# Will this change to a Trainium2 kernel pass its check?

The kernel runs 3 model parts in a row (dcn, ernie, nllbd) on the 8 cores of one Trainium2 chip. It is written with Tile and Bass and kept as a source tree under src/, which a build step joins into one file. The check builds it, runs it in the instruction-level simulator with the race detector on, and compares the outputs with a reference. The source before the change passes.

## The change

~~~diff
--- a/src/plan.py
+++ b/src/plan.py
@@ -6,26 +6,26 @@
 from src.nllbd import plan as nllbd
 LONG = [
     ("dcn.in", 0, 8), ("dcn.c0", 8, 13), ("dcn.d1", 12, 22), ("dcn.d2", 21, 36), ("dcn.c1", 25, 36),
-    ("dcn.d3", 35, 40), ("dcn.c2", 39, 52), ("ernie.norm", 51, 63), ("nllbd.mem", 60, 66), ("ernie.qkv.a", 63, 72),
-    ("ernie.attn.a", 69, 75), ("ernie.o.a", 72, 78), ("ernie.x1.a", 75, 86), ("ernie.up.a", 83, 97),
-    ("ernie.down.a", 94, 99), ("ernie.out.a", 96, 106), ("nllbd.in", 103, 121), ("nllbd.qkv", 118, 124),
-    ("nllbd.attn", 121, 129), ("nllbd.o", 126, 135), ("nllbd.cq", 132, 149), ("nllbd.cattn", 146, 156),
-    ("nllbd.co", 153, 162), ("nllbd.up", 159, 175), ("nllbd.down", 172, 177), ("nllbd.out", 174, 180),
-    ("end", 180, 180),
+    ("dcn.d3", 35, 40), ("dcn.c2", 39, 52), ("ernie.norm", 51, 63), ("nllbd.mem", 60, 66), ("ernie.qkv.a", 63, 71),
+    ("ernie.attn.a", 68, 74), ("ernie.o.a", 71, 77), ("ernie.x1.a", 74, 85), ("ernie.up.a", 82, 95),
+    ("ernie.down.a", 92, 98), ("ernie.out.a", 95, 105), ("nllbd.in", 102, 121), ("nllbd.qkv", 118, 123),
+    ("nllbd.attn", 120, 128), ("nllbd.o", 125, 134), ("nllbd.cq", 131, 149), ("nllbd.cattn", 146, 155),
+    ("nllbd.co", 152, 161), ("nllbd.up", 158, 173), ("nllbd.down", 170, 176), ("nllbd.out", 173, 179),
+    ("end", 178, 179),
 ]
 NORMS = [
-    ("ernie.x1.b", 100, 134), ("ernie.x1.c", 131, 180),
+    ("ernie.x1.b", 99, 133), ("ernie.x1.c", 130, 179),
 ]
 ENDS = [
-    ("ernie.out.b", 155, 170), ("ernie.out.c", 167, 183), ("end.fill", 180, 180),
+    ("ernie.out.b", 154, 169), ("ernie.out.c", 166, 181), ("end.fill", 178, 179),
 ]
 ATTENTION = [
-    ("ernie.attn.e", 72, 86), ("ernie.attn.b", 83, 97), ("ernie.o.b", 94, 109), ("ernie.attn.c", 106, 130),
-    ("ernie.o.c", 127, 180),
+    ("ernie.attn.e", 71, 85), ("ernie.attn.b", 82, 96), ("ernie.o.b", 93, 108), ("ernie.attn.c", 105, 129),
+    ("ernie.o.c", 126, 179),
 ]
 LIGHT = [
-    ("ernie.qkv.e", 63, 75), ("ernie.qkv.b", 72, 86), ("ernie.qkv.c", 83, 109), ("nllbd.ckv", 106, 123),
-    ("ernie.up.b", 120, 147), ("ernie.down.b", 144, 158), ("ernie.up.c", 155, 165), ("ernie.down.c", 162, 180),
+    ("ernie.qkv.e", 63, 74), ("ernie.qkv.b", 71, 85), ("ernie.qkv.c", 82, 108), ("nllbd.ckv", 105, 123),
+    ("ernie.up.b", 120, 147), ("ernie.down.b", 144, 157), ("ernie.up.c", 154, 164), ("ernie.down.c", 161, 179),
 ]
 STAGES = [Stage(*s, chain) for chain, stages in enumerate((LONG, NORMS, ENDS, ATTENTION, LIGHT)) for s in stages]
 FIRST, LAST = "dcn.in", "end"
~~~

## Review

The diff alters the ranges of the stages in LONG, NORMS, ENDS, ATTENTION and LIGHT of src/plan.py, and nothing else. This look reads the whole of that file to find what becomes of the two numbers of a Stage and where Stage comes from.

~~~text
$ cat -n src/plan.py | sed -n '1,70p'
1	from dataclasses import replace
2	from src.common import consts
3	from src.common.arena import Stage
4	from src.dcn import plan as dcn
5	from src.ernie import plan as ernie
6	from src.nllbd import plan as nllbd
7	LONG = [
8	    ("dcn.in", 0, 8), ("dcn.c0", 8, 13), ("dcn.d1", 12, 22), ("dcn.d2", 21, 36), ("dcn.c1", 25, 36),
9	    ("dcn.d3", 35, 40), ("dcn.c2", 39, 52), ("ernie.norm", 51, 63), ("nllbd.mem", 60, 66), ("ernie.qkv.a", 63, 72),
10	    ("ernie.attn.a", 69, 75), ("ernie.o.a", 72, 78), ("ernie.x1.a", 75, 86), ("ernie.up.a", 83, 97),
11	    ("ernie.down.a", 94, 99), ("ernie.out.a", 96, 106), ("nllbd.in", 103, 121), ("nllbd.qkv", 118, 124),
12	    ("nllbd.attn", 121, 129), ("nllbd.o", 126, 135), ("nllbd.cq", 132, 149), ("nllbd.cattn", 146, 156),
13	    ("nllbd.co", 153, 162), ("nllbd.up", 159, 175), ("nllbd.down", 172, 177), ("nllbd.out", 174, 180),
14	    ("end", 180, 180),
15	]
16	NORMS = [
17	    ("ernie.x1.b", 100, 134), ("ernie.x1.c", 131, 180),
18	]
19	ENDS = [
20	    ("ernie.out.b", 155, 170), ("ernie.out.c", 167, 183), ("end.fill", 180, 180),
21	]
22	ATTENTION = [
23	    ("ernie.attn.e", 72, 86), ("ernie.attn.b", 83, 97), ("ernie.o.b", 94, 109), ("ernie.attn.c", 106, 130),
24	    ("ernie.o.c", 127, 180),
25	]
26	LIGHT = [
27	    ("ernie.qkv.e", 63, 75), ("ernie.qkv.b", 72, 86), ("ernie.qkv.c", 83, 109), ("nllbd.ckv", 106, 123),
28	    ("ernie.up.b", 120, 147), ("ernie.down.b", 144, 158), ("ernie.up.c", 155, 165), ("ernie.down.c", 162, 180),
29	]
30	STAGES = [Stage(*s, chain) for chain, stages in enumerate((LONG, NORMS, ENDS, ATTENTION, LIGHT)) for s in stages]
31	FIRST, LAST = "dcn.in", "end"
32	GROUPS = [*dcn.GROUPS, *ernie.GROUPS, *nllbd.GROUPS]
33	LANDING = "dcn.in"
34	LANDINGS = [s.name for s in (*dcn.landings(LANDING), *ernie.landings(LANDING), *nllbd.landings(LANDING))]
35	def slots():
36	    shared = [*consts.slots(FIRST, LAST, "ernie.qkv.c", "ernie.norm"), *(slot for group in GROUPS for slot in group.slots())]
37	    return shared + dcn.slots() + dcn.landings(LANDING) + ernie.slots() + ernie.landings(LANDING) + nllbd.slots() + nllbd.landings(LANDING)
38	def loads():
39	    d, e, n = dcn.loads(), ernie.loads(), nllbd.loads()
40	    held = lambda event, *groups: [replace(load, after=event) for group in groups for load in group]
41	    return [
42	        *d["c0"], *d["cols"],
43	        *held("dcn.x", d["d1"][:1]), *d["d1"][1:], *d["d2"][:1], *d["c1"], *d["two"], *d["d2"][1:], *d["d3"], *d["rows"][:1], *d["c2"], *d["rows"][1:],
44	        *e["cols"], *e["rope"], *n["vectors"][:1], *n["vectors"][2:], *e["heads"], *n["memory"],
45	        *held("ernie.hT.all.a.1", e["out"], n["vectors"][1:2], e["up"], e["down"]),
46	        *held("ernie.h2T.all.a", n["narrow"], n["out"]),
47	        *held("nllbd.in", n["mlp"]),
48	    ]
~~~

Lines 7 to 31 show that each tuple becomes a Stage(name, two numbers, chain) and that Stage comes from src/common/arena.py (line 3). The look at that file is to find what the two numbers decide: order of waits, memory placement, or both.

~~~text
$ cat -n src/common/arena.py | sed -n '1,80p'
1	from dataclasses import dataclass
2	from src.common.dims import BANK, BANKS, P, size_of
3	ALIGN = 32
4	MARGINS = ((16.0, 20.0), (12.0, 15.0), (8.0, 15.0), (5.0, 12.0), (1.0, 10.0))
5	@dataclass(frozen=True)
6	class Stage:
7	    name: str
8	    start: float
9	    end: float
10	    chain: int = 0
11	@dataclass(frozen=True)
12	class Slot:
13	    name: str
14	    shape: tuple
15	    dtype: object
16	    born: str
17	    dies: str
18	    copies: int = 1
19	    @property
20	    def stride(self) -> int:
21	        n = size_of(self.dtype)
22	        for d in self.shape[1:]:
23	            n *= d
24	        return -(-n // ALIGN) * ALIGN
25	    @property
26	    def nbytes(self) -> int:
27	        return self.stride * self.copies
28	def place(slots: list[Slot], stages: list[Stage], margins=MARGINS[-1]) -> tuple[dict[str, int], int]:
29	    near, far = margins
30	    at = {s.name: (i, s) for i, s in enumerate(stages)}
31	    life = {}
32	    for s in slots:
33	        (a, born), (b, dies) = at[s.born], at[s.dies]
34	        assert s.name not in life and born.start <= dies.end, s.name
35	        life[s.name] = (a, born, b, dies)
36	    def before(x, y) -> bool:
37	        (_, _, end, dies), (start, born, _, _) = x, y
38	        if dies.chain == born.chain:
39	            return end < start and dies.end + near <= born.start
40	        return dies.end + far <= born.start
41	    def apart(x, y) -> bool:
42	        return before(x, y) or before(y, x)
43	    done: list[tuple[int, int, tuple]] = []
44	    offsets = {}
45	    for slot in sorted(slots, key=lambda s: (-s.nbytes, life[s.name][0], life[s.name][2])):
46	        mine = life[slot.name]
47	        busy = sorted((lo, hi) for lo, hi, other in done if not apart(mine, other))
48	        start = 0
49	        for lo, hi in busy:
50	            if start + slot.nbytes <= lo:
51	                break
52	            start = max(start, hi)
53	        offsets[slot.name] = start
54	        done.append((start, start + slot.nbytes, mine))
55	    return offsets, max(hi for _, hi, _ in done)
56	class Ring:
57	    def __init__(self, arena: "Arena", first: int, count: int, more: tuple = ()):
58	        assert first + count <= BANKS
59	        self.arena, self.banks, self.count, self.turn = arena, [*range(first, first + count), *more], count + len(more), 0
60	    def next(self, shape, dtype, name: str = "ps"):
61	        nbytes = size_of(dtype)
62	        for d in shape[1:]:
63	            nbytes *= d
64	        wide = -(-nbytes // BANK)
65	        if self.turn % self.count + wide > self.count:
66	            self.turn = 0
67	        bank = self.banks[self.turn % self.count]
68	        self.turn = (self.turn + wide) % self.count
69	        return self.arena.bank(bank, shape, dtype, name)
70	class Arena:
71	    def __init__(self, sbuf, psum, slots: list[Slot], stages: list[Stage], limit: int):
72	        self.sbuf, self.psum = sbuf, psum
73	        self.slots = {s.name: s for s in slots}
74	        for margins in MARGINS:
75	            self.offsets, self.total = place(slots, stages, margins)
76	            if self.total <= limit:
77	                break
78	        assert self.total <= limit, f"the plan takes {self.total} bytes of a partition, {limit} are there"
79	        self.tiles: dict[tuple[str, int], object] = {}
80	        self.bank_of: dict[str, int] = {}
~~~

Lines 28 to 55 show that the numbers decide which slots may share bytes (same chain: earlier index and dies.end + near; other chains: dies.end + far), and lines 74 to 78 pick the first margins that fit the limit. This look is to find how Arena turns shared offsets into tiles and whether a later tile waits for the earlier one.

~~~text
$ cat -n src/common/arena.py | sed -n '79,140p'
79	        self.tiles: dict[tuple[str, int], object] = {}
80	        self.bank_of: dict[str, int] = {}
81	    def sb(self, name: str, copy: int = 0):
82	        slot = self.slots[name]
83	        copy %= slot.copies
84	        if (name, copy) not in self.tiles:
85	            offset = self.offsets[name] + copy * slot.stride
86	            tile = self.sbuf.tile(list(slot.shape), slot.dtype, offset=offset, name=f"{name.replace('.', '_')}_{copy}")
87	            self.tiles[name, copy] = tile
88	        return self.tiles[name, copy]
89	    def bank(self, bank: int, shape, dtype, name: str):
90	        assert shape[0] <= P
91	        tile = self.psum.tile(list(shape), dtype, offset=bank * BANK, name=name)
92	        self.bank_of[tile[:].tensor.name] = bank
93	        return tile
94	    def ring(self, first: int, count: int, more: tuple = ()) -> Ring:
95	        return Ring(self, first, count, more)
~~~

Lines 81 to 88 show that a tile is made at the first sb() of its name with an explicit offset; they do not show whether it waits. This look finds where Arena, STAGES and plan.slots are used in src/, to learn the pool kind and where the limit is passed.

~~~text
$ grep -rnE 'Arena\(|STAGES|plan\.(slots|loads|FIRST|LAST)|tile_pool|limit|\.stage\(|priority|manual|release|no_sync|tile_critical|ctx\.schedule|\.at\(' src
src/schedule.py:29:    with tc.sbuf_pool(name="sbuf", bufs=1) as sbuf, tc.psum_pool(name="psum", bufs=1) as psum, tc.manual_schedule():
src/schedule.py:30:        kit = Kit(tc, ins, outs, sbuf, psum, plan.STAGES, plan.slots(), plan.loads())
src/schedule.py:141:    yield from kit.stage(name, groups)
src/common/kit.py:16:        self.arena = Arena(sbuf, psum, slots, stages, SBUF_LIMIT)
src/common/arena.py:71:    def __init__(self, sbuf, psum, slots: list[Slot], stages: list[Stage], limit: int):
src/common/arena.py:76:            if self.total <= limit:
src/common/arena.py:78:        assert self.total <= limit, f"the plan takes {self.total} bytes of a partition, {limit} are there"
src/common/stream.py:30:        with kit.tc.tile_critical(name=load.slot.replace(".", "_"), done={(sem, 16 * len(parts)): [tile]}):
src/common/stream.py:36:            kit.tc.add_manual_dep(section, self.seen[load.after], sync, reason="load held back for an exchange")
src/common/exchange.py:46:            kit.tc.add_manual_dep(fence.ins, inst.ins.name, sync, reason="sends behind a landed exchange")
src/common/pipeline.py:17:        with self.kit.tc.tile_critical(name=name, done=done):
src/plan.py:30:STAGES = [Stage(*s, chain) for chain, stages in enumerate((LONG, NORMS, ENDS, ATTENTION, LIGHT)) for s in stages]
~~~

The grep shows pools with bufs=1 under manual_schedule at src/schedule.py:29-30 and the limit at kit.py:16. Hazards to settle: (1) total above the limit; (2) a shared slot whose new tile is emitted before the old tile's last use; (3) a cyclic wait from the new sharing. What emission order does schedule.py set?

~~~text
$ cat -n src/schedule.py | sed -n '1,80p'
1	from src import plan
2	from src.common import consts, exchange, outputs
3	from src.common.dims import D, SHARE
4	from src.common.kit import Kit
5	from src.common.mm import warm
6	from src.common.vectors import Vectors
7	from src.common.model import PE, POOL
8	from src.common.norms import root
9	from src.common.weave import AFTER, Chain, weave
10	from src.dcn import cross, deep, pairs, tail
11	from src.dcn import enter as dcn_enter
12	from src.ernie import attention, mlp, oproj, qkv, rope
13	from src.ernie import enter as ernie_enter
14	from src.ernie import leave as ernie_leave
15	from src.ernie.config import A, B, C, QUERIES
16	from src.nllbd import attend, columns, memory, narrow
17	from src.nllbd import enter as nllbd_enter
18	from src.nllbd import leave as nllbd_leave
19	from src.nllbd import mlp as nllbd_mlp
20	OUTPUTS = {"out0": (4, SHARE), "out1.a": (1, SHARE // 2), "out1.e": (1, SHARE // 2), "out1.b": (1, SHARE), "out1.c": (1, SHARE)}
21	EXCHANGES = {
22	    "ernie.hT.all.a.0": 6.5, "ernie.hT.all.a.1": 8.0, "ernie.osum.in.a": 6.0, "ernie.h2T.all.a": 5.2, "ernie.part.in.a": 5.2,
23	    "nllbd.in": 5.5, "nllbd.part.in.o": 4.8, "nllbd.x.all.o": 4.8, "nllbd.part.in.co": 4.8, "nllbd.x.all.co": 4.8,
24	    "nllbd.part.in.down": 4.4,
25	}
26	LATE = {"ernie.part.in.b": 8.0, "ernie.part.in.c": 6.5}
27	SENT = ("ernie.hT.all.a.1", "ernie.h2T.all.a")
28	def run(tc, ins, outs) -> None:
29	    with tc.sbuf_pool(name="sbuf", bufs=1) as sbuf, tc.psum_pool(name="psum", bufs=1) as psum, tc.manual_schedule():
30	        kit = Kit(tc, ins, outs, sbuf, psum, plan.STAGES, plan.slots(), plan.loads())
31	        kit.vec = Vectors(kit, plan.GROUPS)
32	        landings = {name: kit.sb(name)[:] for name in plan.LANDINGS}
33	        landings |= {name: outputs.landing(kit, name, *sizes) for name, sizes in OUTPUTS.items()}
34	        with exchange.opened(kit, landings) as kit.net:
35	            dcn(kit)
36	            kit.exchanges, kit.late, kit.sent, kit.outputs = EXCHANGES, LATE, SENT, make_outputs(kit)
37	            weave(kit, chains(kit))
38	            kit.enter("end.fill")
39	            kit.outputs["out1.c"].finish(fence=True)
40	            nllbd_leave.finish(kit)
41	        kit.enter("end")
42	        print("LOG", kit.model.free[PE], [(n, round(t, 1)) for n, t in kit.log])
43	def make_outputs(kit) -> dict:
44	    y0, ya, yb, yc = (kit.sb(name) for name in ("dcn.y", "ernie.y.a", "ernie.y.b", "ernie.y.c"))
45	    half, out = SHARE // 2, lambda name, *args, **more: outputs.Output(kit, name, *args, **more)
46	    every = [
47	        out("out0", y0[:], 0, 0, blocks=4, pieces=4),
48	        out("out1.a", ya[:], 1, 0, part=(1, 2)),
49	        out("out1.e", yb[:half, :], 1, 0, part=(0, 2)),
50	        out("out1.b", yb[half:, :], 1, 1),
51	        out("out1.c", yc[:], 1, 2),
52	    ]
53	    return {o.name: o for o in every}
54	def dcn(kit) -> None:
55	    consts.make(kit)
56	    dcn_enter.load(kit)
57	    kit.enter("dcn.in")
58	    warm(kit, 60)
59	    turns = kit.ring(2, 4)
60	    dcn_enter.turned(kit, turns, 0)
61	    kit.enter("dcn.c0")
62	    tiles = cross.start(kit, kit.ring(0, 2))
63	    dcn_enter.turned(kit, turns, 1)
64	    dcn_enter.own_channels(kit)
65	    kit.vec.turn("dcn.cols", kit.ring(6, 1))
66	    cross.run(kit, 0, tiles)
67	    kit.enter("dcn.d1")
68	    deep.first(kit, kit.ring(2, 4))
69	    kit.net.swapped("dcn.x1T.other", "dcn.h1T.other.0", "dcn.h1T.other.1")
70	    kit.enter("dcn.d2")
71	    sums = deep.start_second(kit, kit.ring(2, 2))
72	    kit.enter("dcn.c1")
73	    cross.run(kit, 1, pairs.banks(kit.ring(0, 2), 4))
74	    deep.second(kit, sums)
75	    kit.enter("dcn.d3")
76	    sums = deep.last(kit, kit.ring(4, 4))
77	    kit.net.swapped("dcn.x2T.other", "dcn.sum.in")
78	    kit.enter("dcn.c2")
79	    root(kit, kit.sb("fence")[:1, 1:2], 1)
80	    tail.cross(kit, kit.ring(0, 4))
~~~

The first part of src/schedule.py sets up the Kit from the stages at lines 29 to 30. This look reads lines 81 to 160, to find how the chains of stages are interleaved.

~~~text
$ cat -n src/schedule.py | sed -n '81,160p'
81	    tail.total(kit, sums)
82	    tail.norm(kit)
83	    rope.double(kit)
84	    warm(kit, 40)
85	    kit.vec.turn("ernie.cols", kit.ring(3, 1), kit.nc.scalar.copy)
86	    kit.model.reset()
87	    tail.finish(kit, sums)
88	def long_chain(kit):
89	    high, stage, landed = kit.ring(6, 2), kit.stage, kit.net.landed
90	    y0, y1a = kit.outputs["out0"], kit.outputs["out1.a"]
91	    kit.hooks = {
92	        "ernie.hT.all.a.1": [lambda: ernie_enter.gather(kit, "b")],
93	        "ernie.osum.in.a": [lambda: ernie_enter.gather(kit, "c")],
94	        "ernie.h2T.all.a": [lambda: y0.send(2)],
95	        "nllbd.in": [lambda: y0.send(1)],
96	        "nllbd.x.all.o": [y0.send, y1a.send, y1a.own, y0.finish, y1a.finish],
97	    }
98	    yield from in_warm_bank(kit, "ernie.norm", ernie_enter.run(kit, kit.ring(0, 4)))
99	    yield from rope.tables(kit, kit.ring(2, 2))
100	    yield PE, 0.2
101	    kit.vec.turn("nllbd.turned", kit.ring(7, 1))
102	    yield from stage("nllbd.mem", memory.turned(kit, kit.ring(0, 2)))
103	    wide = kit.ring(6, 2, more=(0, 1, 2))
104	    yield from stage("ernie.qkv.a", qkv.run(kit, wide, QUERIES["a"], early=True))
105	    yield from stage("ernie.attn.a", attention.attend(kit, "a", (0,), high, high, high))
106	    yield from stage("ernie.o.a", oproj.run(kit, high, A))
107	    yield from stage("ernie.x1.a", oproj.norm(kit, high, A))
108	    yield PE, 0.2
109	    kit.vec.turn("nllbd.norms", high)
110	    yield from stage("ernie.up.a", mlp.up(kit, high, A))
111	    yield from stage("ernie.down.a", mlp.down(kit, high, A))
112	    y0.own()
113	    yield from stage("ernie.out.a", ernie_leave.run(kit, high, A))
114	    yield from stage("nllbd.in", nllbd_enter.send(kit))
115	    halves, stats = yield from nllbd_enter.begin(kit)
116	    yield from narrow.norm(kit, high, halves, stats, "a")
117	    yield from columns.start(kit)
118	    yield from stage("nllbd.qkv", narrow.qkv(kit, high))
119	    yield from stage("nllbd.attn", attend.own(kit, high))
120	    yield from stage("nllbd.o", residual(kit, high, "o"))
121	    yield from stage("nllbd.cq", narrow.norm(kit, high, *columns.gathered(kit, "o"), "c"))
122	    yield from narrow.cross_q(kit, high)
123	    yield AFTER, "nllbd.ckv"
124	    yield from stage("nllbd.cattn", attend.cross(kit, high))
125	    yield from stage("nllbd.co", residual(kit, high, "co"))
126	    yield from stage("nllbd.up", narrow.norm(kit, high, *columns.gathered(kit, "co"), "m"))
127	    yield from nllbd_mlp.up(kit, high)
128	    yield from stage("nllbd.down", nllbd_mlp.down(kit, high))
129	    ps = yield from columns.bias(kit, high, "down")
130	    yield from stage("nllbd.out", nllbd_leave.run(kit, ps))
131	def residual(kit, ring, name: str):
132	    ps = yield from columns.bias(kit, ring, name)
133	    yield from columns.add(kit, ps, name, kit.sb("nllbd.x")[:])
134	    yield from columns.gather(kit, name)
135	def chains(kit) -> list[Chain]:
136	    some, attends, light = kit.ring(5, 1), kit.ring(0, 3), kit.ring(3, 2)
137	    every = (norm_chain(kit, some), long_chain(kit), end_chain(kit, some), attention_chain(kit, attends), light_chain(kit, light))
138	    return [Chain(rank, groups) for rank, groups in enumerate(every)]
139	def in_warm_bank(kit, name: str, groups):
140	    kit.warm_bank_taken = True
141	    yield from kit.stage(name, groups)
142	    kit.warm_bank_taken = False
143	def norm_chain(kit, ring):
144	    for c in (B, C):
145	        yield from kit.net.landed(f"ernie.osum.in.{c.name}")
146	        yield from in_warm_bank(kit, f"ernie.x1.{c.name}", oproj.norm(kit, ring, c))
147	def end_chain(kit, ring):
148	    landed = kit.net.landed
149	    yield AFTER, "ernie.x1.c"
150	    yield from landed("ernie.part.in.b")
151	    yield from in_warm_bank(kit, "ernie.out.b", ernie_leave.run(kit, ring, B))
152	    for name in ("out1.e", "out1.b"):
153	        yield POOL, 0.1
154	        kit.outputs[name].send()
155	        kit.outputs[name].own()
156	    yield from landed("ernie.part.in.c")
157	    yield from in_warm_bank(kit, "ernie.out.c", ernie_leave.run(kit, ring, C))
158	    yield POOL, 0.1
159	    kit.outputs["out1.c"].send()
160	    kit.outputs["out1.c"].own()
~~~

Lines 28 to 160 hand five chains to weave(), two of them defined further down; the yields AFTER printed so far name "nllbd.ckv" and "ernie.x1.c", and kit.stage/enter name the stages. kit.py:16 passes the limit to Arena. Does Kit use a stage's start or end for anything besides place?

~~~text
$ cat -n src/common/kit.py | sed -n '1,80p'
1	from src.common.arena import Arena
2	from src.common.model import Model, Timed
3	from src.common.pipeline import Pipeline
4	from src.common.stream import Stream
5	SBUF_LIMIT = 207 * 1024
6	def whole(tensor):
7	    return tensor[tuple(slice(None) for _ in tensor.shape)]
8	class Kit:
9	    def __init__(self, tc, ins, outs, sbuf, psum, stages, slots, loads):
10	        self.model = Model()
11	        self.tc, self.nc = tc, Timed(tc.nc, self.model)
12	        self.ins = {name: whole(t) for name, t in ins.items()}
13	        self.outs = [whole(t) for t in outs]
14	        self.stages = {s.name for s in stages}
15	        self.entered: set[str] = set()
16	        self.arena = Arena(sbuf, psum, slots, stages, SBUF_LIMIT)
17	        self.model.bank_of = self.arena.bank_of
18	        self.warm_bank_taken = False
19	        self.flags: set[str] = set()
20	        self.stream, self.pipeline = Stream(self, loads), Pipeline(self)
21	        self.sb, self.ring = self.arena.sb, self.arena.ring
22	        self.exchanges: dict[str, float] = {}
23	        self.late: dict[str, float] = {}
24	        self.sent: tuple = ()
25	        self.hooks: dict[str, list] = {}
26	        self.log: list[tuple[str, float]] = []
27	        self.rank = self.tc.nc.sync.partition_id()
28	        self.parity = self.rank % 2
29	        self.rank_dve = self.tc.nc.vector.partition_id()
30	        self.parity_dve = self.rank_dve % 2
31	        self.net = None
32	        self.vec = None
33	    def enter(self, stage: str) -> None:
34	        assert stage in self.stages, stage
35	        self.entered.add(stage)
36	        self.log.append((stage, self.model.now))
37	        self.stream.pump()
38	    def stage(self, name: str, groups):
39	        self.enter(name)
40	        yield from groups
41	        self.flags.add(name)
42	        self.log.append((name + ".end", self.model.now))
43	    def born(self, slot: str) -> bool:
44	        return self.arena.slots[slot].born in self.entered
45	    def event(self, name: str, inst=None) -> None:
46	        self.stream.event(name, inst)
~~~

No emission times are printed so far. The new sharing between chains at margins (1, 10) is: dies ernie.up.a with born ernie.attn.c or nllbd.ckv; dies ernie.qkv.c or ernie.o.b with born nllbd.qkv; dies nllbd.o with born ernie.down.b. Which slots in src/ die or are born at those stages?

~~~text
$ grep -rnE '"(ernie\.)?(up\.a|qkv\.c|o\.b|attn\.c|qkv|nllbd\.qkv|nllbd\.ckv|ernie\.x1\.c|nllbd\.in)"|Slot\(.*(up|qkv|attn|\.o\.|x1|ckv)|def slots|born|f"(ernie\.)?(up|qkv|o|attn|x1)\.\{' src
src/ernie/plan.py:7:GROUPS = [Group("ernie.cols", {"ernie_g_a": D, "ernie_g_m": D}, "dcn.in", "dcn.c2", "ernie.x1.c")]
src/ernie/plan.py:18:        Slot(at("raw"), (P, n), BF16, at("qkv"), at("qkv"), copies=3),
src/ernie/plan.py:19:        Slot(at("rope"), (P, n), BF16, at("qkv"), at("qkv"), copies=4),
src/ernie/plan.py:20:        *([Slot(at("vT"), (P, n), BF16, at("qkv"), at("qkv"))] if q.keys else []),
src/ernie/plan.py:25:        Slot(at("p"), (P, 1, keys * P), BF16, at("attn"), at("attn"), copies=3),
src/ernie/plan.py:26:        Slot(at("pT"), (P, keys, HEADS, P), BF16, at("attn"), at("attn"), copies=2),
src/ernie/plan.py:27:        Slot(at("sm"), (P, 3, 1), F32, at("attn"), at("attn"), copies=4),
src/ernie/plan.py:31:    first_mix = {"a": "ernie.attn.a", "b": "ernie.attn.e", "c": "ernie.attn.c"}[c.name]
src/ernie/plan.py:34:        Slot(at("osum"), (P, CORES, KD, c.share), BF16, at("o"), at("x1")),
src/ernie/plan.py:35:        Slot(at("x1T"), (P, KD, c.share), F32, at("x1"), at("out")),
src/ernie/plan.py:36:        Slot(at("x1g"), (P, KD, c.share), F32, at("x1"), at("x1")),
src/ernie/plan.py:37:        Slot(at("sq"), (P, KD, c.share), BF16, at("x1"), at("x1")),
src/ernie/plan.py:38:        Slot(at("ms"), (c.share, 1), F32, at("x1"), at("x1")),
src/ernie/plan.py:39:        Slot(at("diag"), (c.share, c.share), F32, at("x1"), at("x1")),
src/ernie/plan.py:40:        Slot(at("h2T"), (P, KD, c.share), BF16, at("x1"), at("up")),
src/ernie/plan.py:41:        Slot(at("th"), (P, c.tokens), F32, at("up"), at("up"), copies=2),
src/ernie/plan.py:42:        Slot(at("act"), (P, c.tokens), F32, at("up"), at("up"), copies=2),
src/ernie/plan.py:43:        Slot(at("hidT"), (P, KH, c.tokens), BF16, at("up"), at("down")),
src/ernie/plan.py:48:def landings(born: str) -> list[Slot]:
src/ernie/plan.py:49:    out = [Slot(f"ernie.hT.all.a.{half}", (P, CORES, KD // 2, SHARE), BF16, born, "ernie.qkv.e") for half in range(2)]
src/ernie/plan.py:50:    out += [Slot(f"ernie.hT.all.{name}", (P, CORES, KD, SHARE), BF16, born, f"ernie.qkv.{name}") for name in "bc"]
src/ernie/plan.py:54:            Slot(at("osum.in"), (P, CORES, KD, c.share), BF16, born, at("x1")),
src/ernie/plan.py:55:            Slot(at("h2T.all"), (P, CORES, KD, c.share), BF16, born, at("up")),
src/ernie/plan.py:56:            Slot(at("part.in"), (P, CORES, KD, c.share), BF16, born, at("out")),
src/ernie/plan.py:59:def slots() -> list[Slot]:
src/ernie/plan.py:60:    qkv, attn = "ernie.qkv.c", "ernie.attn.c"
src/ernie/plan.py:64:        *(Slot(f"ernie.hT.{name}", (P, KD, SHARE), BF16, "ernie.norm", "ernie.attn.a") for name in "abc"[:PARTS]),
src/ernie/plan.py:65:        Slot("ernie.wq", (P, KD, HEADS * P), BF16, "dcn.in", qkv),
src/ernie/plan.py:66:        Slot("ernie.wk", (P, KD, P), BF16, "dcn.in", qkv),
src/ernie/plan.py:67:        Slot("ernie.wv", (P, KD, P), BF16, "dcn.in", qkv),
src/ernie/plan.py:68:        Slot("ernie.wo", (P, HEADS, D), BF16, "dcn.c2", f"ernie.o.{C.name}"),
src/ernie/plan.py:69:        Slot("ernie.wg", (P, KD, HIDDEN), BF16, "ernie.norm", f"ernie.up.{C.name}"),
src/ernie/plan.py:70:        Slot("ernie.wu", (P, KD, HIDDEN), BF16, "ernie.norm", f"ernie.up.{C.name}"),
src/ernie/plan.py:74:        Slot("ernie.cosT", (P, TOKENS), BF16, "ernie.norm", qkv),
src/ernie/plan.py:75:        Slot("ernie.sinT", (P, TOKENS), BF16, "ernie.norm", qkv),
src/ernie/plan.py:76:        Slot("ernie.y0T", (P, KD, MINE), BF16, "ernie.norm", f"ernie.x1.{C.name}"),
src/ernie/plan.py:81:        Slot("ernie.qT", (P, HEADS, TOKENS), BF16, "ernie.qkv.a", attn),
src/ernie/plan.py:82:        Slot("ernie.kT", (P, TOKENS), BF16, "ernie.qkv.a", attn),
src/ernie/plan.py:83:        Slot("ernie.v", (P, BLOCKS, P), BF16, "ernie.qkv.a", attn),
src/nllbd/plan.py:9:    Group("nllbd.norms", {**{f"nllbd_{v}_{n}": D for n in "acm" for v in "gb"}, "nllbd_b_up": HIDDEN}, "ernie.qkv.a", "ernie.up.a", "nllbd.up"),
(119 lines in all)
~~~

The grep shows slots dying at ernie.up.a (at("up") for c a: th, act, h2T, the landing h2T.all) and at ernie.qkv.c (wq, wk, wv, cosT, sinT, landing hT.all.c); the born side for nllbd is unseen. What does src/nllbd/plan.py give birth to at nllbd.qkv and nllbd.ckv?

~~~text
$ cat -n src/nllbd/plan.py | sed -n '1,80p'
1	from src.common.arena import Slot
2	from src.common.dims import BF16, CORES, D, F32, KD, P
3	from src.common.stream import blocks, whole
4	from src.nllbd.columns import SENT
5	from src.common.vectors import Group
6	from src.nllbd.config import HEADS, HIDDEN, MEM_BLOCKS, MEMORY, TOKENS
7	GROUPS = [
8	    Group("nllbd.turned", {f"nllbd_b_{n}": P for n in ("q", "k", "cq", "ck")}, "dcn.in", "ernie.norm", "nllbd.cq"),
9	    Group("nllbd.norms", {**{f"nllbd_{v}_{n}": D for n in "acm" for v in "gb"}, "nllbd_b_up": HIDDEN}, "ernie.qkv.a", "ernie.up.a", "nllbd.up"),
10	    Group("nllbd.rows", {"nllbd_b_cv": P, "nllbd_b_v": P, "nllbd_b_o": P, "nllbd_b_co": P, "nllbd_b_down": P}, "dcn.in", "", "nllbd.out"),
11	]
12	KH = HIDDEN // P
13	def slots() -> list[Slot]:
14	    narrow = {"wq": "qkv", "wk": "qkv", "wv": "qkv", "wcq": "cq", "wck": "ckv", "wcv": "ckv"}
15	    return [Slot(f"nllbd.{n}", (P, KD, P), BF16, "ernie.o.a" if last != "ckv" else "dcn.c2", f"nllbd.{last}") for n, last in narrow.items()] + [
16	        Slot("nllbd.wo", (P, D), BF16, "ernie.o.a", "nllbd.attn"),
17	        Slot("nllbd.wco", (P, D), BF16, "ernie.o.a", "nllbd.cattn"),
18	        Slot("nllbd.wup", (P, KD, HIDDEN), BF16, "ernie.out.a", "nllbd.up"),
19	        Slot("nllbd.wd", (P, KH, D), BF16, "ernie.out.a", "nllbd.down"),
20	        Slot("nllbd.mem", (P, MEM_BLOCKS, D), BF16, "dcn.c2", "nllbd.mem"),
21	        Slot("nllbd.memT", (P, KD, MEMORY), BF16, "nllbd.mem", "nllbd.ckv"),
22	        Slot("nllbd.ckT", (P, MEMORY), BF16, "nllbd.ckv", "nllbd.cattn"),
23	        Slot("nllbd.cv", (P, MEM_BLOCKS, P), BF16, "nllbd.ckv", "nllbd.cattn"),
24	        Slot("nllbd.x", (TOKENS, P), F32, "nllbd.in", "nllbd.out"),
25	        Slot("nllbd.row", (TOKENS, SENT), F32, "nllbd.o", "nllbd.up", copies=2),
26	        Slot("nllbd.stat", (TOKENS, 2, 6), F32, "nllbd.in", "nllbd.qkv"),
27	        Slot("nllbd.mv", (TOKENS, 2), F32, "nllbd.in", "nllbd.up"),
28	        Slot("nllbd.rstd", (TOKENS, 1), F32, "nllbd.in", "nllbd.up"),
29	        Slot("nllbd.h", (TOKENS, D), BF16, "nllbd.in", "nllbd.up"),
30	        Slot("nllbd.hT", (P, KD, TOKENS), BF16, "nllbd.in", "nllbd.up"),
31	        Slot("nllbd.qT", (P, TOKENS), BF16, "nllbd.qkv", "nllbd.cattn"),
32	        Slot("nllbd.kT", (P, TOKENS), BF16, "nllbd.qkv", "nllbd.attn"),
33	        Slot("nllbd.v", (TOKENS, P), BF16, "nllbd.qkv", "nllbd.attn"),
34	        Slot("nllbd.p", (TOKENS, HEADS, MEMORY), BF16, "nllbd.attn", "nllbd.cattn"),
35	        Slot("nllbd.pT", (P, HEADS, MEM_BLOCKS, TOKENS), BF16, "nllbd.attn", "nllbd.cattn"),
36	        Slot("nllbd.sm", (TOKENS, 3, HEADS), F32, "nllbd.attn", "nllbd.cattn"),
37	        Slot("nllbd.mix", (P, TOKENS), BF16, "nllbd.attn", "nllbd.cattn"),
38	        Slot("nllbd.hidT", (P, KH, TOKENS), BF16, "nllbd.up", "nllbd.down"),
39	        Slot("nllbd.part", (TOKENS, D), BF16, "nllbd.attn", "nllbd.out", copies=3),
40	        Slot("nllbd.last", (TOKENS, P), BF16, "nllbd.out", "end"),
41	    ]
42	def landings(born: str) -> list[Slot]:
43	    return [
44	        Slot("nllbd.in", (P, D), BF16, born, "nllbd.qkv"),
45	        *(Slot(f"nllbd.part.in.{name}", (TOKENS, CORES, P), BF16, born, f"nllbd.{last}") for name, last in (("o", "o"), ("co", "co"), ("down", "out"))),
46	        *(Slot(f"nllbd.x.all.{name}", (TOKENS, CORES, SENT), F32, born, f"nllbd.{last}") for name, last in (("o", "cq"), ("co", "up"))),
47	        Slot("nllbd.last.all", (TOKENS, CORES, P), BF16, born, "end"),
48	    ]
49	def loads():
50	    narrow = lambda n: blocks(f"nllbd.w{n}", f"nllbd_w_{n}", KD, 0, P)
51	    mem = lambda kit: kit.ins["nllbd_mem"].rearrange("(b p) d -> p b d", p=P)
52	    memory = [narrow("ck"), narrow("cv"), whole("nllbd.mem", mem)]
53	    return {
54	        "vectors": [g.load() for g in GROUPS],
55	        "memory": memory,
56	        "narrow": [narrow(n) for n in ("q", "k", "v", "cq")],
57	        "out": [whole(f"nllbd.w{n}", lambda kit, n=n: kit.ins[f"nllbd_w_{n}"]) for n in ("o", "co")],
58	        "mlp": [blocks("nllbd.wup", "nllbd_w_up", KD, 0, HIDDEN), blocks("nllbd.wd", "nllbd_w_down", KH, 0, D)],
59	    }
~~~

At nllbd.qkv qT, kT and v are born; at nllbd.ckv ckT and cv; no slot of this file dies at nllbd.in or is born at end. The lost pairs (dies nllbd.in with born ernie.x1.c, dies ernie.out.b with born end) thus find no nllbd slot at those two stages. Still open is whether a new tile over an old one's bytes waits. Where in lib/concourse does a tile placed at an explicit offset take its waits on overlapping tiles?

~~~text
$ grep -rnE 'offset: *(int|Optional)|offset=offset|overlap.*(tile|release)|(tile|release).*overlap|def manual_schedule|def release|def sbuf_pool' lib/concourse
(library or docs, not printed)
~~~

The grep over lib/concourse pointed to tile_rust.pyi lines 128 and 174 (the tile method with an offset, and release). What does the stub at those lines say about a tile with an explicit offset that overlaps another, and when an older tile is released?

~~~text
$ cat -n lib/concourse/tile_rust.pyi | sed -n '118,180p'
(library or docs, not printed)
~~~

The lines read show an offset argument and a release method, without a text on them; the waits on overlapping tiles stay unread. The hazard that lines of src/ can decide is lost sharing, hence more bytes: at margins (1, 10), pairs dies nllbd.in with born ernie.x1.c, and dies ernie.out.b with born end. Which literals in src/ name a slot that dies or is born at those stages or at end.fill?

~~~text
$ grep -rnE '"(nllbd\.in|end\.fill|end|ernie\.out\.b|ernie\.up\.a)"|LAST\b|\b(first|last|dies|born)\b.*Slot\(|Slot\(.*\b(first|last|first_mix|born|dies)\b|at\("out"\)' src
src/ernie/plan.py:33:        Slot(at("mix"), (P, HEADS, CORES, c.share), BF16, first_mix, at("o")),
src/ernie/plan.py:35:        Slot(at("x1T"), (P, KD, c.share), F32, at("x1"), at("out")),
src/ernie/plan.py:44:        Slot(at("part"), (P, CORES, KD, c.share), BF16, at("down"), at("out")),
src/ernie/plan.py:45:        Slot(at("yT"), (P, KD, c.share), BF16, at("out"), at("out")),
src/ernie/plan.py:46:        Slot(at("y"), (c.share, D), BF16, at("out"), "end" if c is A else "end.fill"),
src/ernie/plan.py:49:    out = [Slot(f"ernie.hT.all.a.{half}", (P, CORES, KD // 2, SHARE), BF16, born, "ernie.qkv.e") for half in range(2)]
src/ernie/plan.py:50:    out += [Slot(f"ernie.hT.all.{name}", (P, CORES, KD, SHARE), BF16, born, f"ernie.qkv.{name}") for name in "bc"]
src/ernie/plan.py:54:            Slot(at("osum.in"), (P, CORES, KD, c.share), BF16, born, at("x1")),
src/ernie/plan.py:55:            Slot(at("h2T.all"), (P, CORES, KD, c.share), BF16, born, at("up")),
src/ernie/plan.py:56:            Slot(at("part.in"), (P, CORES, KD, c.share), BF16, born, at("out")),
src/nllbd/plan.py:9:    Group("nllbd.norms", {**{f"nllbd_{v}_{n}": D for n in "acm" for v in "gb"}, "nllbd_b_up": HIDDEN}, "ernie.qkv.a", "ernie.up.a", "nllbd.up"),
src/nllbd/plan.py:15:    return [Slot(f"nllbd.{n}", (P, KD, P), BF16, "ernie.o.a" if last != "ckv" else "dcn.c2", f"nllbd.{last}") for n, last in narrow.items()] + [
src/nllbd/plan.py:24:        Slot("nllbd.x", (TOKENS, P), F32, "nllbd.in", "nllbd.out"),
src/nllbd/plan.py:26:        Slot("nllbd.stat", (TOKENS, 2, 6), F32, "nllbd.in", "nllbd.qkv"),
src/nllbd/plan.py:27:        Slot("nllbd.mv", (TOKENS, 2), F32, "nllbd.in", "nllbd.up"),
src/nllbd/plan.py:28:        Slot("nllbd.rstd", (TOKENS, 1), F32, "nllbd.in", "nllbd.up"),
src/nllbd/plan.py:29:        Slot("nllbd.h", (TOKENS, D), BF16, "nllbd.in", "nllbd.up"),
src/nllbd/plan.py:30:        Slot("nllbd.hT", (P, KD, TOKENS), BF16, "nllbd.in", "nllbd.up"),
src/nllbd/plan.py:40:        Slot("nllbd.last", (TOKENS, P), BF16, "nllbd.out", "end"),
src/nllbd/plan.py:44:        Slot("nllbd.in", (P, D), BF16, born, "nllbd.qkv"),
src/nllbd/plan.py:45:        *(Slot(f"nllbd.part.in.{name}", (TOKENS, CORES, P), BF16, born, f"nllbd.{last}") for name, last in (("o", "o"), ("co", "co"), ("down", "out"))),
src/nllbd/plan.py:46:        *(Slot(f"nllbd.x.all.{name}", (TOKENS, CORES, SENT), F32, born, f"nllbd.{last}") for name, last in (("o", "cq"), ("co", "up"))),
src/nllbd/plan.py:47:        Slot("nllbd.last.all", (TOKENS, CORES, P), BF16, born, "end"),
src/nllbd/columns.py:12:    own = kit.sb("nllbd.in")[:TOKENS, bass.ds(kit.rank_dve * P, P)]
src/nllbd/columns.py:13:    yield DVE, 0.25, kit.sb("nllbd.in")[:]
src/nllbd/enter.py:7:    kit.net.gather("nllbd.in", kit.sb("ernie.y.a")[:], "R q f -> S (R q) f")
src/nllbd/enter.py:9:    x, halves = kit.sb("nllbd.in"), []
src/schedule.py:23:    "nllbd.in": 5.5, "nllbd.part.in.o": 4.8, "nllbd.x.all.o": 4.8, "nllbd.part.in.co": 4.8, "nllbd.x.all.co": 4.8,
src/schedule.py:38:            kit.enter("end.fill")
src/schedule.py:41:        kit.enter("end")
src/schedule.py:95:        "nllbd.in": [lambda: y0.send(1)],
src/schedule.py:110:    yield from stage("ernie.up.a", mlp.up(kit, high, A))
src/schedule.py:114:    yield from stage("nllbd.in", nllbd_enter.send(kit))
src/schedule.py:151:    yield from in_warm_bank(kit, "ernie.out.b", ernie_leave.run(kit, ring, B))
src/dcn/plan.py:45:        Slot("dcn.y", (P, D), BF16, "dcn.c2", "end"),
src/dcn/plan.py:49:        Slot("dcn.x1T.other", (P, WHO, KO, TOKENS), BF16, born, "dcn.c1"),
src/dcn/plan.py:50:        *(Slot(f"dcn.h1T.other.{i}", (P, WHO, KH // 2, TOKENS), BF16, born, "dcn.c1") for i in range(2)),
src/dcn/plan.py:51:        Slot("dcn.x2T.other", (P, KO, TOKENS), BF16, born, "dcn.c2"),
src/dcn/plan.py:52:        Slot("dcn.sum.in", (P, D), BF16, born, "dcn.c2"),
src/common/consts.py:8:        Slot("ident", (P, P), BF16, first, last),
(60 lines in all)
~~~

No literal in the printed lines gives a slot death at nllbd.in or birth at end, so neither lost pair costs bytes there; 40 of 60 lines were printed, so this is not complete. Still open: the waits on overlapping tiles, and the numeric total. What does the check of the changed kernel give?

## Verdict

1. The change alters the Stage numbers alone. arena.py:28-55 uses them to place slots; kit.py:14 keeps stage names, and the emission order comes from schedule.py (read to line 160) and weave(), which the diff leaves alone.
2. Same-chain sharing, arena.py:38-39 at margins (1, 10): the gaps in LONG keep their sign, for example o.a 77+1<=82, down.a 98+1<=102, nllbd.qkv 123+1<=125, up.a 95+1>95.
3. New cross-chain sharing, arena.py:40: deaths at ernie.up.a (95+10<=105; before 97+10>106) with births at ernie.attn.c or nllbd.ckv; deaths at ernie.qkv.c or ernie.o.b (108+10<=118; before 109+10>118) with births at nllbd.qkv; deaths at nllbd.o (134+10<=144; before 135+10>144) with births at ernie.down.b. The planned gap is still 10, so the later tile is likely emitted after the last use of the older. The weave's real times and the wait on an overlapping tile were not read: open, weighed as low.
4. Landings are born at dcn.in (plan.py:33-34), so a landing is the earlier side of any sharing; a remote write over a reused place is unlikely.
5. Out of memory, arena.py:74-78 against 207*1024 (kit.py:5): lost pairs are nllbd.in/ernie.x1.c (121+10>130) and ernie.out.b/end (169+10>178); the printed slots show no death at nllbd.in and no birth at end. Sort order (arena.py:45) uses indices and is unchanged. The total was not computed: open, the heaviest risk, yet likely within the limit.

Forecast: passes.

## The check

~~~text
tile_stack_dcn_ernie_nllbd.py: 43 modules, 2044 lines
Relative error of output 0 in the simulator: 3.301e-03
Relative error of output 1 in the simulator: 4.539e-03
Relative error of output 2 in the simulator: 5.675e-03
1 passed
~~~

## What the pass rests on

The check passed with relative errors 3.301e-03, 4.539e-03 and 5.675e-03, which leaves open what happens when tiles share bytes while both are in use. What do the pages of docs/ say of a tile with an explicit offset?

~~~text
$ grep -rnE 'offset=|explicit offset|tile slot|tile release|released? (when|after|at|by)|last use|implicit(ly)? release' docs
(library or docs, not printed)
~~~

The grep answers: docs/trainium-docs/programming-models/02-tile.md lines 48 to 65 cover tiles with offsets, which may overlap while waits are added on a first write. What does the section say of an older tile that is used again after a newer tile over its bytes was written?

~~~text
$ cat -n docs/trainium-docs/programming-models/02-tile.md | sed -n '46,66p'
(library or docs, not printed)
~~~

Lines 48 and 62 of 02-tile.md bear on this, for tiles placed with offset=: the first write of such a tile is held until the last use of whichever tiles were written before it on those bytes, and a single instruction reading from one tile and writing to another over the same bytes stops the compile. What does the build do once the rule for sharing between chains, arena.py:40, counts the start of the last stage instead of its end?

Line 40 of src/common/arena.py lets slots of different chains share bytes once the last stage of the older one has ended, plus far. The new numbers in src/plan.py act through this test. With the start of that stage instead, and far left out, a slot born at ernie.attn.b (82) may lie over ernie.wq, which ernie.qkv.c (82 to 108) still reads. The first write of the new tile then waits for a last use that the woven order likely puts behind it, and the build should stop with a cycle of waits.

~~~diff
--- a/src/common/arena.py
+++ b/src/common/arena.py
@@ -37,7 +37,7 @@
         (_, _, end, dies), (start, born, _, _) = x, y
         if dies.chain == born.chain:
             return end < start and dies.end + near <= born.start
-        return dies.end + far <= born.start
+        return dies.start <= born.start
     def apart(x, y) -> bool:
         return before(x, y) or before(y, x)
     done: list[tuple[int, int, tuple]] = []
~~~

A deadlock at the build is likely: Tile's scheduler should find a tile's first write waiting for the release of an older tile whose last use stands later in the manual order; the 8 cores should never run.

~~~text
tile_stack_dcn_ernie_nllbd.py: 43 modules, 2044 lines
E   concourse.bass_interp.DeadlockException: Deadlock detected!
E   Tile nllbd_norms_0_5584 (needed by I-5585, InstTensorCopy from src/common/model.py:115) is waiting for a slot of tag 'offset=97024 bytes=224 bufs=1 align_bytes=32' of pool 'sbuf' (bufs=1); live tiles on the bytes of that tag's free slots: ernie_wq_0_1541.
E   If tiles on the same bytes must be live at the same time, give one of them other bytes, for example with offset= or a larger ring window.
Core 0 deadlocked waiting for tile slot nllbd_norms_0_5584 (space=SB, bytes=28672, tag=Some("offset=97024 bytes=224 bufs=1 align_bytes=32_sbuf_95")) in I-5585
(cores stuck: [0]; every core's waits and its program are in check.log)
1 failed
~~~

## Why

The new numbers in src/plan.py act through place() in src/common/arena.py, where line 40 lets slots of different chains share bytes if the planned end of the older slot's last stage, plus a margin, is no later than the start of the younger's first stage. With that rule the changed kernel passed. By 02-tile.md, a tile placed with offset= has its first write held until the last use of whichever tiles were written before it on those bytes. With the last stage's start and no margin, the build deadlocked: nllbd_norms_0_5584 waited for bytes on which ernie_wq_0_1541 was live. The try removed end and margin together, so it isolates neither, nor any new pair. In these runs, sharing between chains counted from a last stage's end plus a margin held, and from its start without one deadlocked.

Read before the verdict: src/plan.py:1-70, src/common/arena.py:1-80, src/common/arena.py:79-140, src/schedule.py:1-80, src/schedule.py:81-160, src/common/kit.py:1-80, src/nllbd/plan.py:1-80, lib/concourse/tile_rust.pyi:118-180.
